# Will this change to a Trainium2 kernel pass its check?

The kernel runs 3 model parts in a row (gemma, jetmoe, whisper) on the 8 cores of one Trainium2 chip. It is written with Tile and Bass and kept as a source tree under src/, which a build step joins into one file. The check builds it, runs it in the instruction-level simulator with the race detector on, and compares the outputs with a reference. The source before the change passes.

## The change

~~~diff
--- a/src/common/order.py
+++ b/src/common/order.py
@@ -35,15 +35,12 @@
     def __init__(self, k, units, needs):
         self.k, self.units, self.needs = k, units, needs
         self.evacuate, self.pending = None, ""
-        self.loads = []
-    def run(self, names, load=True):
+    def run(self, names):
         for name in names.split():
             assert not self.pending or not self.needs(name, self.pending), (name, self.pending)
             after = self.units.pop(name)()
             self.settle()
             self.evacuate, self.pending = after, name
-            if self.loads and load:
-                self.k.stream.behind([self.loads.pop(0)], self.k.last)
     def settle(self):
         if self.evacuate:
             self.evacuate()
--- a/src/jetmoe/dispatch.py
+++ b/src/jetmoe/dispatch.py
@@ -28,10 +28,11 @@
     return SUMS.one(k.bank[k.map.banks("gathered") :], j)
 def gather_tile(k, b):
     for j in range(ND):
-        k.nc.tensor.matmul(
+        last = k.nc.tensor.matmul(
             gather_place(k, j), x_blocks(k, b)[:, j, :], k.pick[:, b, :],
             start=b == 0 and j % PER_BANK == 0, stop=b == TB - 1, skip_group_check=True,
         )
+    return last
 def slot_scales_prepare(k, b):
     parts = [part[:, b : b + 1] for part in k.rs_parts]
     split(k.nc, *parts, k.rstd[:, b : b + 1])
--- a/src/jetmoe/order.py
+++ b/src/jetmoe/order.py
@@ -75,8 +75,9 @@
         slot_scales(k, earlier)
     last_bank(k)
     k.tc.mark_branch_hint_location(FALL_BACK, "LikelyTaken", [PE, DVE, POOL])
-    gather_tile(k, TB - 1)
+    last = gather_tile(k, TB - 1)
     keep_own_rows(k, TB - 1)
+    return last
 def last_scale(k):
     sum_squares(k, TB - 1)
     scale_tile(k, TB - 1)
--- a/src/jetmoe/routed.py
+++ b/src/jetmoe/routed.py
@@ -44,19 +44,20 @@
 def head(banks):
     return [(j, f) for b in range(banks) for j in range(HEAD) for f in range(PER_BANK * b, min(PER_BANK * (b + 1), NF))]
 def gate_projection(k, p):
-    cut, rows, wait = 6 * PER_BANK, HEAD + 1, k.nc.tensor.wait_ge
-    order = head(6) + [(HEAD, f) for f in range(cut)]
+    cut, rows, wait = 6 * PER_BANK, HEAD + 2, k.nc.tensor.wait_ge
+    order = head(6) + [(j, f) for j in range(HEAD, rows) for f in range(cut)]
     for fs in (range(cut, NF - 1), (NF - 1,)):
         order += [(j, f) for j in range(rows) for f in fs]
     order += [(j, f) for j in range(rows, ND) for f in range(NF)]
+    def last_tile():
+        for _ in shared_products(k, TB - 1):
+            pass
+        k.last_shared.then_inc(p.tile3, 1)
     def turn_all():
         slot_scales(k, TB - 1)
         wait(p.tile3, 3)
         shared_turn(k).then_inc(p.tile3, 1)
-    for _ in shared_products(k, TB - 1):
-        pass
-    k.last_shared.then_inc(p.tile3, 1)
-    before = {(HEAD, 0): turn_all, (0, cut): lambda: wait(p.slots, 1), (0, NF - 1): lambda: wait(p.tile3, 5)}
+    before = {(HEAD, 0): last_tile, (0, cut): turn_all, (0, NF - 1): lambda: wait(p.tile3, 5)}
     Projection(k, p, 0).run(order, before)
 def gate_banks():
     for b in range(N_BANKS):
--- a/src/schedule.py
+++ b/src/schedule.py
@@ -16,10 +16,9 @@
 )
 from src.jetmoe.plan import place_gates, place_x as place_x_jetmoe
 from src.whisper.config import D as D_WHISPER
-from src.whisper.loads import load_first, load_qkv
+from src.whisper.loads import load_first, load_rest
 from src.whisper.order import (
-    before_x, cross_half, early_units, first_norm, first_residual, late_keys, mlp_half as whisper_mlp, queries,
-    self_attention,
+    before_x, cross_half, early_units, first_norm, first_residual, mlp_half as whisper_mlp, queries, self_attention,
 )
 from src.whisper.plan import open_exchange, place_first, place_late, place_middle, place_small, place_x
 def gemma(g, j):
@@ -61,12 +60,11 @@
     registers(j)
     sum_parts(g, 3)
     share_tile(j, 1, lambda: share(g, 3, "z"))
+    take_tile(j, 2)
     output_columns(g, 3)
-    take_tile(j, 2)
     scale_tile(j, 2)
     share_tile(j, 2, lambda: hand_on(3))
-    feed(j, 10, g.ex_out.last_send)
-    last_tile(j)
+    feed(j, 10, last_tile(j))
     for t in range(NT):
         store_gemma(g, t)
     end_gemma(g)
@@ -94,10 +92,9 @@
     for i in range(len(BATCHES)):
         finish_batch(j, i, hand_on)
         if i == 1:
-            load_qkv(w, j.ex.last_send)
+            load_rest(w, j.ex.last_send)
     early_units(w, "K01 K10 T20 T21 K11")
     end(j)
-    late_keys(w)
 def whisper(j, w):
     open_exchange(w)
     place_small(w)
--- a/src/whisper/layer_norm.py
+++ b/src/whisper/layer_norm.py
@@ -7,7 +7,7 @@
     nc, tile = k.nc, k.map.tile
     st = tile("keep", "ln1_st", [T, 3, 6], F32)
     for n, (lo, hi) in enumerate(CHUNKS):
-        arrived = nc.vector.bn_stats(out=st[:, n, :], in_=k.x[:, lo:hi])
+        nc.vector.bn_stats(out=st[:, n, :], in_=k.x[:, lo:hi])
     mv = tile("keep", "ln1_mv", [T, 2], F32)
     nc.vector.bn_aggr(out=mv[:], in_=st[:])
     rstd = tile("keep", "ln1_rstd", [T, 1], F32)
@@ -16,7 +16,6 @@
         nc.vector.tensor_scalar(
             out=k.xn[:, cols], in0=k.x[:, cols], scalar1=mv[:, 0:1], scalar2=rstd[:], op0=ALU.subtract, op1=ALU.mult
         )
-    return arrived
 def ln1_transpose(k):
     pt = k.map.bank("hT", [P, 6, T], BF16)
     pt2 = k.map.bank("hT", [P, 4, T], BF16, turn=1)
--- a/src/whisper/loads.py
+++ b/src/whisper/loads.py
@@ -1,5 +1,4 @@
-from src.common.stream import Load, as_row, by_partition, by_tile, whole
-from src.whisper.config import NK, NM
+from src.common.stream import Load, as_row, by_partition, by_tile, in_steps, whole
 def vectors(k):
     first = [(k.rowsA[n : n + 1], s) for n, s in enumerate(("g_a", "b_a"))]
     first += [(k.b_qkv[:, n], "b_" + s) for n, s in enumerate("qkv")] + [(k.b_ck[:], "b_ck")]
@@ -14,27 +13,20 @@
 def load_first(k):
     keys = [mem(k, 0), *halves(k.w_ck, by_partition(k.ins["w_ck"])), mem(k, 1), mem(k, 2)]
     k.stream.section("whisper_first", [vectors(k)[0], *keys])
-def load_qkv(k, after):
-    w_qkv = [whole(w, by_partition(k.ins["w_" + s])) for w, s in zip(k.w_qkv, "qkv")]
-    k.stream.section("whisper_qkv", [*w_qkv, mem(k, 3)], after=after)
-def load_second(k, after):
-    wo = k.ins["w_o"][:, :].rearrange("(i r) c -> r i c", r=320)
-    mid = k.ins["w_o"][:, :].rearrange("(i r) c -> i r c", r=320)[:, 128:192].rearrange("i (s q) c -> i s (q c)", q=2)
-    full = Load([k.w_oO], [(k.w_oO[:, 0::2], wo[0:128]), (k.w_oO[:, 1::2], wo[192:320])])
-    middle = Load([k.w_oC], [(k.w_oC[:].rearrange("p q c -> p (q c)"), mid)])
-    up_bias = Load([k.b_up], [(k.b_up[:], as_row(k.ins["b_up"]))])
-    k.stream.section("whisper_second", [vectors(k)[1], full, middle, up_bias], after=after, window=(3, 3))
-def middle_loads(k):
-    w_cq = whole(k.w_cq, by_partition(k.ins["w_cq"]))
-    groups = [mem(k, 4), w_cq, mem(k, 5)], halves(k.w_cv, by_partition(k.ins["w_cv"]))
-    return [[piece for load in group for piece in load.pieces] for group in groups]
-def late_loads(k):
+def load_rest(k, after):
     ins = k.ins
-    wco = ins["w_co"][:, :].rearrange("(i r) c -> r i c", r=320)
-    wup = by_partition(ins["w_up"])
-    wd = by_partition(ins["w_down"])
-    co = [(k.w_coO[:, 0::2], wco[0:128]), (k.w_coO[:, 1::2], wco[192:320]), (k.w_coC[:], wco[128:192])]
-    up = [(k.w_up[:, a : a + 1], wup[:, a : a + 1]) for a in range(NK)]
-    down = [(k.w_down[:, m, lo : lo + 640], wd[:, m, lo : lo + 640]) for m in range(NM) for lo in (0, 640)]
-    return co + up + down
+    def by_pair(name):
+        return ins[name][:, :].rearrange("(i r) c -> r i c", r=320)
+    def outer(tile, name):
+        rows = by_pair(name)
+        return Load([tile], [(tile[:, 0::2], rows[0:128]), (tile[:, 1::2], rows[192:320])])
+    w_qkv = [whole(w, by_partition(ins["w_" + s])) for w, s in zip(k.w_qkv, "qkv")]
+    middle = ins["w_o"][:, :].rearrange("(i r) c -> i r c", r=320)[:, 128:192].rearrange("i (s q) c -> i s (q c)", q=2)
+    w_o = [outer(k.w_oO, "w_o"), Load([k.w_oC], [(k.w_oC[:].rearrange("p q c -> p (q c)"), middle)])]
+    w_cv = halves(k.w_cv, by_partition(ins["w_cv"]))
+    w_co = [outer(k.w_coO, "w_co"), Load([k.w_coC], [(k.w_coC[:], by_pair("w_co")[128:192])])]
+    up_bias = Load([k.b_up], [(k.b_up[:], as_row(ins["b_up"]))])
+    mlp = [in_steps(k.w_up, by_partition(ins["w_up"]), 2), in_steps(k.w_down, by_partition(ins["w_down"]), 1)]
+    loads = [*w_qkv, mem(k, 3), vectors(k)[1], mem(k, 4), mem(k, 5), *w_o, whole(k.w_cq, by_partition(ins["w_cq"]))]
+    k.stream.section("whisper_rest", [*loads, *w_cv, *w_co, up_bias, *mlp], after=after)
 
--- a/src/whisper/order.py
+++ b/src/whisper/order.py
@@ -9,7 +9,6 @@
 )
 from src.whisper.cross_kv import kv_units, reads, swap_k, swap_v
 from src.whisper.layer_norm import ln1_normalize, ln1_transpose
-from src.whisper.loads import late_loads, load_second, middle_loads
 from src.whisper.mlp import (
     down, exchange_partials, final_residual, fold_up, gather_output, mlp, reduce_columns, store,
 )
@@ -23,18 +22,14 @@
     constants(k)
     core_registers(k)
     k.bg = Background(k, kv_units(k), reads)
-    k.late = late_loads(k)
-    k.middle = middle_loads(k)
     feature_columns(k, k.rowsA, k.lnA, k.map.bank("ln_rows", [P, NK, 2]))()
     qkv_bias(k)
 def early_units(k, names):
     k.bg.run(names)
     k.bg.settle()
-def late_keys(k):
-    k.stream.behind([piece for pieces in k.middle for piece in pieces], k.last)
 def first_norm(k):
     k.mem_banks, k.kv_banks = "memT", "kv"
-    load_second(k, ln1_normalize(k))
+    ln1_normalize(k)
     k.warm(3, 4)
     ln1_transpose(k)
     k.warm(4, 4)
@@ -47,7 +42,6 @@
     project_qkv(k, 2)
 def self_attention(k):
     run = k.bg.run
-    k.bg.loads += k.late
     self_transposes(k)
     run("K20 T30 T31")
     self_scores(k, 0)
@@ -89,15 +83,15 @@
     spread_cq(k)
     bg.run("V10 V11 V20")
     cross_q(k)
-    bg.run("V21", load=False)
+    bg.run("V21")
     swap_cq(k)
     cross_q_tiles(k)
     bg.settle()
     swap_v(k, 0, 3)
     k.kv_banks = "kv_last"
     k.res2 = residual(k, "residual2", k.x1f, 5, 2, "res2", more=6)
-def value(k, f, load=True):
-    k.bg.run("V%d0 V%d1" % (f, f), load=load)
+def value(k, f):
+    k.bg.run("V%d0 V%d1" % (f, f))
     k.bg.settle()
     swap_v(k, f, f + 1)
 def scores(k):
@@ -108,9 +102,9 @@
     cross_scores(k, 1)
     cross_softmax(k, 1)
     k.nc.scalar.preload_act_table_set("gelu_apprx_tanh_and_others")
-    value(k, 4, load=False)
+    value(k, 4)
     cross_norm(k, 0)
-    value(k, 5, load=False)
+    value(k, 5)
 def mix(k):
     for j, g in ((0, 0), (1, 0), (0, 1), (1, 1)):
         cross_transpose(k, j, g)
@@ -126,7 +120,6 @@
     fold_up(k, (0, 1, 2))
     co_projection(k, lambda: k.warm(2, 3))
     fold_up(k, (3, 4))
-    k.stream.behind(k.bg.loads, k.sums_sent)
     final_residual(k)
     k.warm(4, 6)
 def cross_half(k):
~~~

## Review

The diff moves the last tile's shared_products and turn_all to other places in gate_projection and changes which call feeds the whisper stream. Which lines of src increment or wait on tile3, slots and last_shared, and where are gather_tile, slot_scales, shared_products and in_steps defined or called?

~~~text
$ grep -rnE 'tile3|p\.slots|slots\b|last_shared|shared_products|shared_turn|gather_tile|slot_scales|last_tile|load_qkv|load_second|in_steps|\.behind\(|def feed|feed\(|HEAD\b' src
src/jetmoe/dispatch.py:29:def gather_tile(k, b):
src/jetmoe/dispatch.py:35:def slot_scales_prepare(k, b):
src/jetmoe/dispatch.py:40:def slot_scales_place(k):
src/jetmoe/dispatch.py:42:def slot_scales(k, b):
src/jetmoe/dispatch.py:43:    out = slot_scales_place(k)
src/jetmoe/dispatch.py:48:def take_slot_scales(k):
src/jetmoe/dispatch.py:49:    return copy(k.nc, DVE, k.slot_rstd[:], slot_scales_place(k))
src/jetmoe/down.py:76:    slots = k.ring.holding(2 * N_PIECES, 2 * N_PIECES + len(DOWN))
src/jetmoe/down.py:77:    done[p.rows[N_GROUPS - 1], 2] += [k.yw, k.const.ident, k.hid, *k.bank, *slots]
src/jetmoe/down.py:80:    slots = k.ring.holding(2 * N_PIECES, 2 * N_PIECES + START)
src/jetmoe/down.py:81:    done = {(p.descending, 1): [k.hid, *k.bank, *slots], (p.sent, 2): [k.s_send, k.hs_all, k.wsd]}
src/jetmoe/config.py:34:HEAD = 3
src/jetmoe/route.py:40:def number_slots(k):
src/jetmoe/route.py:73:    k.n_slots, k.overflows = load_values(k, k.starts[0:1, E : E + 2], engines, 0, CAP, CLAMPED)
src/jetmoe/shared.py:8:def shared_products(k, b):
src/jetmoe/shared.py:14:    k.last_shared = accumulate(k.nc, out, pairs[half:], first=False)
src/jetmoe/shared.py:28:    bank = k.bank[k.map.banks("shared_turned")][:].bitcast(BF16).rearrange("p (a b q) -> p a b q", a=2, b=TB)
src/jetmoe/shared.py:30:def shared_turn(k):
src/jetmoe/order.py:7:    evacuate_gathered, gather_tile, norm_scale, slot_scales, slot_scales_prepare, sum_squares,
src/jetmoe/order.py:13:    add_slots, last_bank, open_exchange, open_hidden, place_early, place_experts, place_ring, place_routed, place_rows,
src/jetmoe/order.py:17:    count_routed, load_lengths, load_window_starts, make_tables, number_slots, owner_totals, pick_mine,
src/jetmoe/order.py:21:from src.jetmoe.shared import shared_activate, shared_gather, shared_products, shared_rows_exchange
src/jetmoe/order.py:27:def feed(k, end, after=None):
src/jetmoe/order.py:28:    add_slots(k, min(end, RING + ONCE))
src/jetmoe/order.py:41:    number_slots(k)
src/jetmoe/order.py:60:    gather_tile(k, b)
src/jetmoe/order.py:65:    slot_scales_prepare(k, b)
src/jetmoe/order.py:67:    steps = shared_products(k, b)
src/jetmoe/order.py:73:def last_tile(k):
src/jetmoe/order.py:75:        slot_scales(k, earlier)
src/jetmoe/order.py:78:    gather_tile(k, TB - 1)
src/jetmoe/plan.py:41:def add_slots(k, end):
src/jetmoe/plan.py:42:    for n in range(len(k.ring.slots), end):
src/jetmoe/plan.py:43:        k.ring.slots.append(k.map.tile(f"slot{n}", f"slot{n}", [P, PIECE]))
src/jetmoe/routed.py:5:    BLOCKS_PER_PIECE, CAP, HEAD, ND, NF, N_BANKS, N_GROUPS, N_PIECES, ONCE, PER_BANK, SUMS, TB,
src/jetmoe/routed.py:7:from src.jetmoe.dispatch import slot_scales, take_slot_scales
src/jetmoe/routed.py:8:from src.jetmoe.shared import shared_activate, shared_products, shared_turn, take_turned
src/jetmoe/routed.py:11:        for name in ("started", "descending", "tile3", "slots", "scaled", "gated", "weighed", "upped", "filled", "summed", "sent"):
src/jetmoe/routed.py:45:    return [(j, f) for b in range(banks) for j in range(HEAD) for f in range(PER_BANK * b, min(PER_BANK * (b + 1), NF))]
src/jetmoe/routed.py:47:    cut, rows, wait = 6 * PER_BANK, HEAD + 1, k.nc.tensor.wait_ge
(108 lines in all)
~~~

The diff places gate_projection in src/jetmoe/routed.py, and the grep shows slot_scales and shared_products imported there, but the grep was cut at 40 lines, before any line of it showed the tile3 waits, in_steps, load_second or the behind calls. What runs on each engine around tile3 and slots, and in what order do the banks fill and drain?

~~~text
$ cat -n src/jetmoe/routed.py | sed -n '1,80p'
1	from src.common.ring import Blocks, Signals
2	from src.common.steps import critical, step
3	from src.common.types import AF, ALU, P
4	from src.jetmoe.config import (
5	    BLOCKS_PER_PIECE, CAP, HEAD, ND, NF, N_BANKS, N_GROUPS, N_PIECES, ONCE, PER_BANK, SUMS, TB,
6	)
7	from src.jetmoe.dispatch import slot_scales, take_slot_scales
8	from src.jetmoe.shared import shared_activate, shared_products, shared_turn, take_turned
9	class Pipeline:
10	    def __init__(self, k):
11	        for name in ("started", "descending", "tile3", "slots", "scaled", "gated", "weighed", "upped", "filled", "summed", "sent"):
12	            setattr(self, name, k.sems.one(name))
13	        for name in ("full", "cut", "turned", "rows"):
14	            setattr(self, name, k.sems.many(name, N_GROUPS))
15	        self.freed = k.ring.freed
16	        self.signal = Signals()
17	def slots_matmul(k, out, lhsT, rhs, first, **how):
18	    if first:
19	        return k.nc.tensor.matmul(out, lhsT, rhs, skip_group_check=True, **how)
20	    reg = k.shape_reg
21	    return k.nc.tensor.matmul(
22	        out.shape_from_register(reg), lhsT, rhs.shape_from_register(reg), skip_group_check=True, **how
23	    )
24	class Projection:
25	    def __init__(self, k, p, phase):
26	        self.k, self.p, self.phase = k, p, phase
27	        self.blocks = Blocks(k.ring, k.nc.tensor, phase * N_PIECES, N_PIECES, BLOCKS_PER_PIECE)
28	    def run(self, order, before=()):
29	        k, p, phase = self.k, self.p, self.phase
30	        before = dict(before)
31	        for j, f in order:
32	            w = self.blocks.at(j * NF + f, P)
33	            before.pop((j, f), lambda: None)()
34	            b, slot = divmod(f, PER_BANK)
35	            mm = slots_matmul(
36	                k, SUMS.one(k.bank, f), w, k.hT[:, j, :],
37	                first=j == 0, start=j == 0 and slot == 0, stop=j == ND - 1,
38	            )
39	            sems = [p.started] if (phase, j, f) == (1, 0, 0) else []
40	            if j == ND - 1 and (slot == PER_BANK - 1 or f == NF - 1):
41	                sems.append(p.filled)
42	            p.signal(mm, *sems, *self.blocks.used(j * NF + f))
43	        assert not before
44	def head(banks):
45	    return [(j, f) for b in range(banks) for j in range(HEAD) for f in range(PER_BANK * b, min(PER_BANK * (b + 1), NF))]
46	def gate_projection(k, p):
47	    cut, rows, wait = 6 * PER_BANK, HEAD + 1, k.nc.tensor.wait_ge
48	    order = head(6) + [(HEAD, f) for f in range(cut)]
49	    for fs in (range(cut, NF - 1), (NF - 1,)):
50	        order += [(j, f) for j in range(rows) for f in fs]
51	    order += [(j, f) for j in range(rows, ND) for f in range(NF)]
52	    def turn_all():
53	        slot_scales(k, TB - 1)
54	        wait(p.tile3, 3)
55	        shared_turn(k).then_inc(p.tile3, 1)
56	    for _ in shared_products(k, TB - 1):
57	        pass
58	    k.last_shared.then_inc(p.tile3, 1)
59	    before = {(HEAD, 0): turn_all, (0, cut): lambda: wait(p.slots, 1), (0, NF - 1): lambda: wait(p.tile3, 5)}
60	    Projection(k, p, 0).run(order, before)
61	def gate_banks():
62	    for b in range(N_BANKS):
63	        yield b, slice(PER_BANK * b, min(PER_BANK * (b + 1), NF))
64	def slot_scale(k, n):
65	    return k.slot_rstd[:].rearrange("p (f s) -> p f s", f=1).to_broadcast([P, n, CAP])
66	def activate_gate(k, p):
67	    nc, mult = k.nc, ALU.mult
68	    for b, fs in gate_banks():
69	        n = fs.stop - fs.start
70	        src, sg, scale = SUMS.of_bank(k.bank[b], n), k.sg[:, fs, :], slot_scale(k, n)
71	        waits = [(p.slots, 1), (p.filled, b + 1)]
72	        step(nc.vector, waits, lambda: nc.vector.tensor_tensor(sg, src, scale, mult), p.scaled)
73	        step(nc.scalar, [(p.scaled, b + 1)], lambda: nc.scalar.activation(sg, sg, AF.Silu), p.gated)
74	    for b, fs in gate_banks():
75	        sg, scale = k.sg[:, fs, :], slot_scale(k, fs.stop - fs.start)
76	        step(nc.vector, [(p.gated, b + 1)], lambda: nc.vector.tensor_tensor(sg, sg, scale, mult), p.weighed)
77	def multiply_up(k, p):
78	    for b, fs in gate_banks():
79	        src, dst, sg = SUMS.of_bank(k.bank[b], fs.stop - fs.start), k.hid[:, fs, :], k.sg[:, fs, :]
80	        waits = [(p.weighed, b + 1), (p.filled, N_BANKS + b + 1)]
~~~

Lines 46-60 show turn_all at (HEAD, 0) before the change; the diff puts it at (0, cut), replacing the PE wait on p.slots 1. Hazards: the drained slot-scale place overwritten by (0, cut), the shared place overwritten, tile3 counts 3 and 5 met differently, ring slots freed late. From p.slots at line 71: who increments tile3 and slots, and after which waits?

~~~text
$ cat -n src/jetmoe/routed.py | sed -n '80,140p'
80	        waits = [(p.weighed, b + 1), (p.filled, N_BANKS + b + 1)]
81	        step(k.nc.vector, waits, lambda: k.nc.vector.tensor_tensor(dst, src, sg, ALU.mult), p.upped)
82	def gate_section(k, p):
83	    nc = k.nc
84	    slots = k.ring.holding(0, N_PIECES)
85	    used = [k.hsT, *k.hs, k.sg_shared, k.rstd, k.const.ident, k.sg, k.hT, k.slot_rstd, *k.bank]
86	    used += [k.rs_wide[-1], k.pick, k.ws, k.x_main, k.x_rest]
87	    with critical(k, "gate", {(p.tile3, 5): used + slots}):
88	        k.shape_reg = nc.tensor.shape_register(0)
89	        nc.tensor.move_shape([k.shape_reg], [[(1, k.n_slots)]])
90	        gate_projection(k, p)
91	        shared_activate(k, TB - 1, p.tile3)
92	        step(nc.scalar, [(p.tile3, 4)], lambda: take_turned(k), p.tile3)
93	        step(nc.vector, [(p.tile3, 4)], lambda: take_slot_scales(k), p.slots)
94	        activate_gate(k, p)
95	def up_section(k, p):
96	    freed = {(0, PER_BANK * b): lambda b=b: k.nc.tensor.wait_ge(p.scaled, b + 1) for b in range(N_BANKS)}
97	    slots, once = k.ring.holding(N_PIECES + ONCE, 2 * N_PIECES), k.ring.holding(N_PIECES, N_PIECES + ONCE)
98	    done = {(p.started, 1): [k.hid, *k.bank, *slots], (p.upped, N_BANKS): [k.sg, k.hT, *once]}
99	    with critical(k, "up", done):
100	        Projection(k, p, 1).run(head(N_BANKS) + [(j, f) for j in range(HEAD, ND) for f in range(NF)], freed)
101	        multiply_up(k, p)
~~~

The first grep put gather_tile at dispatch.py 29, slot_scales at 42 and take_slot_scales at 48; the lines of routed.py printed so far call the last two without showing a place. Which PSUM bank and columns do slot_scales and take_slot_scales use?

~~~text
$ cat -n src/jetmoe/dispatch.py | sed -n '1,60p'
1	import concourse.bass as bass
2	from src.common.handover import Turned
3	from src.common.matmul import copy, evacuate_scaled
4	from src.common.norms import rsqrt, square_sum
5	from src.common.spread import split
6	from src.common.types import ACT, ALU, DVE, P
7	from src.jetmoe.config import CAP, COLS, D, EPS, MAIN, ND, N_MAIN, PER_BANK, STRIDE, SUMS, TB
8	def input_columns(k, block, t, own):
9	    for tile in k.x_send[t % 2]:
10	        block.release(tile)
11	    sources = [lambda j: own[:, j:MAIN:2], lambda j: own[:, bass.ds(k.rest_at + j, (COLS - MAIN) // 2, 2)]]
12	    Turned(k, block, k.g_own, "outT", t).send(sources, k.x_send[t % 2], (k.x_main[:, t], k.x_rest[:, t]))
13	def turned_blocks(k, tokens):
14	    main = [k.x_main[:, tokens, n // 2, n % 2, :] for n in range(N_MAIN)]
15	    return main + [k.x_rest[:, tokens, j, :] for j in range(ND - N_MAIN)]
16	def sum_squares(k, b):
17	    junk = k.map.tile("junk", f"junk{len(k.junk)}", [P, D])
18	    k.junk.append(junk)
19	    square_sum(k.nc, k.x[b], k.ssq[:, b : b + 1], junk[:])
20	    k.map.free("junk")
21	def norm_scale(k, b):
22	    col = slice(b, b + 1)
23	    k.nc.vector.tensor_scalar(k.mean[:, col], k.ssq[:, col], 1.0 / D, EPS, ALU.mult, ALU.add)
24	    rsqrt(k, k.rstd[:, col], k.mean[:, col])
25	def x_blocks(k, b):
26	    return k.x[b].rearrange("p (q j) -> p j q", j=ND)
27	def gather_place(k, j):
28	    return SUMS.one(k.bank[k.map.banks("gathered") :], j)
29	def gather_tile(k, b):
30	    for j in range(ND):
31	        k.nc.tensor.matmul(
32	            gather_place(k, j), x_blocks(k, b)[:, j, :], k.pick[:, b, :],
33	            start=b == 0 and j % PER_BANK == 0, stop=b == TB - 1, skip_group_check=True,
34	        )
35	def slot_scales_prepare(k, b):
36	    parts = [part[:, b : b + 1] for part in k.rs_parts]
37	    split(k.nc, *parts, k.rstd[:, b : b + 1])
38	    for n, part in enumerate(parts):
39	        copy(k.nc, DVE, k.rs_wide[b][:, n], part.to_broadcast([P, P]))
40	def slot_scales_place(k):
41	    return k.bank[6][:, 2 * STRIDE : 2 * STRIDE + CAP]
42	def slot_scales(k, b):
43	    out = slot_scales_place(k)
44	    for n in range(2):
45	        k.nc.tensor.matmul(
46	            out, k.rs_wide[b][:, n], k.pick[:, b, :], start=False, stop=(b, n) == (TB - 1, 1), skip_group_check=True
47	        )
48	def take_slot_scales(k):
49	    return copy(k.nc, DVE, k.slot_rstd[:], slot_scales_place(k))
50	def evacuate_gathered(k, numbers):
51	    banks = k.bank[k.map.banks("gathered") :]
52	    for n in numbers:
53	        js = slice(PER_BANK * n, min(PER_BANK * (n + 1), ND))
54	        src = SUMS.of_bank(banks[n], js.stop - js.start)
55	        if n % 2 == 0:
56	            gains = k.gT[:, js].rearrange("p (j s) -> p j s", s=1).to_broadcast(src.shape)
57	            k.nc.vector.tensor_tensor(k.hT[:, js, :], src, gains, ALU.mult)
58	        else:
59	            moves = [(k.hT[:, j, :], gather_place(k, j), j) for j in range(js.start, js.stop)]
60	            evacuate_scaled(k.nc, ACT, moves, k.gT)
~~~

Line 41 puts the slot scales in bank 6 from column 2*STRIDE; line 93 has vector read them after tile3 4, and line 59's slots wait disappears. Open hazards: that bank overwritten, the shared place, and the load order. From the import at dispatch.py line 7: what are PER_BANK, NF and STRIDE, and which f lands on bank 6 at that column?

~~~text
$ cat -n src/jetmoe/config.py | sed -n '1,50p'
1	from src.common.matmul import Accumulators
2	from src.common.plan import BANKS
3	from src.common.types import EIGHT, N_CORES, P
4	T = 512
5	TB = T // P
6	D = 2048
7	ND = D // P
8	COLS = 288
9	MAIN = 256
10	N_MAIN = 2 * (D // COLS)
11	E = 8
12	F = 2816
13	NF = F // P
14	FS = 1408
15	FSL = FS // N_CORES
16	FSA, FSB = P, FSL - P
17	FSJ = FSL // 16
18	DSL = D // N_CORES
19	OWN = T // N_CORES
20	QOWN = OWN // TB
21	EPS = 1e-5
22	CAP = 168
23	WIN = 32
24	STRIDE = 170
25	PER_BANK = 3
26	SUMS = Accumulators(PER_BANK, CAP, STRIDE)
27	N_BANKS = 8
28	UNIT = 2048
29	PIECE = 2 * UNIT
30	N_PIECES = ND * F // PIECE
31	BLOCKS_PER_PIECE = PIECE // P
32	RING = 11
33	ONCE = 2
34	HEAD = 3
35	GROUPS = ((0, 6), (6, 6), (12, 2), (14, 2))
36	N_GROUPS = len(GROUPS)
37	DOWN_BANKS = ((0, 3), (3, 3), (6, 3), (9, 3), (12, 2), (14, 2))
38	CUT_BANKS, TURN_BANKS, SUM_BANKS = (BANKS["jetmoe"][name] for name in ("cut", "turned", "sums"))
39	BATCHES = ((0,), (1,), (2, 3))
40	IN_SBUF = (2, 4, 8)
41	DOWN = (
42	    [(r, 2, 0, 16) for r in range(0, 10, 2)]
43	    + [(r, 4, 0, 6) for r in range(10, 22, 4)]
44	    + [(10, 3, 6, 10), (13, 3, 6, 10)]
45	    + [(16, 3, 6, 6), (19, 3, 6, 6)]
46	    + [(16, 3, 12, 4), (19, 2, 12, 4), (21, 1, 12, 4)]
47	)
48	COMPLETE = (7, 11, 14, 14)
49	SEND_BEHIND = 2 * N_PIECES + COMPLETE[0] + 1
50	def input_shard_spec():
~~~

The import of shared_products and shared_turn at routed.py line 8 leads to shared.py. With last_tile moved behind head(6) to (HEAD, 0), which banks do shared_products and shared_turn write, and which steps of shared_activate raise tile3?

~~~text
$ cat -n src/jetmoe/shared.py | sed -n '1,55p'
1	from src.common.matmul import accumulate, copy, turn
2	from src.common.steps import step
3	from src.common.types import ACT, AF, ALU, BF16, N_CORES, P, ts
4	from src.jetmoe.config import DSL, FSA, FSB, FSJ, FSL, OWN, TB
5	from src.jetmoe.dispatch import turned_blocks
6	def shared_bank(k, b):
7	    return k.bank[k.map.banks("shared")[b]]
8	def shared_products(k, b):
9	    out = shared_bank(k, b)[:, 0 : 2 * FSL].rearrange("p (n f) -> p n f", n=2)
10	    pairs = [(x, k.ws[:, :, n, :]) for n, x in enumerate(turned_blocks(k, b))]
11	    half = len(pairs) // 2
12	    accumulate(k.nc, out, pairs[:half], last=False)
13	    yield
14	    k.last_shared = accumulate(k.nc, out, pairs[half:], first=False)
15	def shared_activate(k, b, sem=None):
16	    nc, bank = k.nc, shared_bank(k, b)
17	    rs, sg, hs = k.rstd[:, b : b + 1], k.sg_shared, k.hs[b]
18	    def by_block(ap):
19	        return ap.rearrange("p (i j) -> p j i", j=FSJ)
20	    def activate():
21	        return nc.scalar.activation(sg[:], bank[:, 0:FSL], AF.Silu, scale=rs)
22	    def multiply():
23	        out, up = hs[:].rearrange("p (j i) -> p j i", j=FSJ), by_block(bank[:, FSL : 2 * FSL])
24	        return nc.vector.scalar_tensor_tensor(out, up, rs, by_block(sg[:]), ALU.mult, ALU.mult)
25	    step(nc.scalar, [(sem, 1)] if sem else [], activate, sem)
26	    step(nc.vector, [(sem, 2)] if sem else [], multiply, sem)
27	def turned_places(k):
28	    bank = k.bank[k.map.banks("shared_turned")][:].bitcast(BF16).rearrange("p (a b q) -> p a b q", a=2, b=TB)
29	    return bank[:, 0], bank[0:FSB, 1]
30	def shared_turn(k):
31	    for place, f in zip(turned_places(k), (slice(0, FSA), slice(FSA, FSL))):
32	        last = turn(k.nc, k.const.ident, [(place[:, b, :], hs[:, f]) for b, hs in enumerate(k.hs)])
33	    return last
34	def take_turned(k):
35	    for a, (place, rows) in enumerate(zip(turned_places(k), (FSA, FSB))):
36	        last = copy(k.nc, ACT, k.hsT[0:rows, a, :].rearrange("p (b q) -> p b q", b=TB), place)
37	    return last
38	def shared_gather(k):
39	    nj = P // 16
40	    return [
41	        k.ex_hidden.everyone(
42	            k.hs_all[:, js, :], src, tracked=True, repeat="R (j i) f -> S (R i) j f", sizes={"j": js.stop - js.start}
43	        )
44	        for src, js in ((k.hsT[:, 0, :], slice(0, nj)), (k.hsT[0:FSB, 1, :], slice(nj, FSJ)))
45	    ]
46	def shared_down_banks(k):
47	    return [k.bank[n] for n in k.map.banks("shared_rows")]
48	def shared_down_products(k, p):
49	    for b in range(TB):
50	        place = shared_down_banks(k)[b // 2][:, ts(b % 2, DSL)]
51	        for j in range(FSJ):
52	            mm = k.nc.tensor.matmul(
53	                place, k.hs_all[:, j, ts(b, P)], k.wsd[:, j, :], start=j == 0, stop=j == FSJ - 1, skip_group_check=True
54	            )
55	            p.signal(mm, *[p.summed] * (j == FSJ - 1))
~~~

With cut = 18, f = 20 lies in bank 6 at column 340, the columns of the slot scales; with line 59's slots wait gone, no line printed makes PE wait for vector's read before it. The bank numbers of shared and shared_turned are unprinted. From config line 38: which bank numbers does BANKS jetmoe give, and which memory does common/plan.py give the whisper load tiles?

~~~text
$ grep -rnE 'shared|gathered|last_bank|"cut"|BANKS|w_(co|up|down|cv|cq|o)' src/common/plan.py
3:N_BANKS = 8
46:    "shared": _at(_GEMMA, "mixT", 0, 16896),
76:    "load3": _at(_JETMOE, "shared", 8192, 6400),
77:    "w_mid": _at(_JETMOE, "shared", 14592, 13056),
80:    "w_up": _at(_JETMOE, "slot1", 0, 18432),
82:    "w_down": _at(_JETMOE, "slot4", 0, 15872),
93:BANKS = {
115:        "w_up": (5, 3),
117:        "w_up_section": (1, 3, 5),
125:        "all": tuple(range(N_BANKS)),
126:        "shared": (0, 0, 0, 7),
127:        "shared_turned": 7,
128:        "shared_rows": (6, 7),
129:        "gathered": 1,
130:        "cut": ({"vector": 0, "scalar": 1}, {"vector": 2, "scalar": 3}, {"vector": 4}, {"scalar": 5}),
~~~

The import of Blocks and Signals at routed.py line 1 leads to common/ring.py; config gives 32 blocks in a piece, and rows = 5 makes blocks (4, 0) to (4, 7) of piece 2 run before (0, cut). Does used signal a piece by its last block index, or by a count of blocks, and can at block on the ring?

~~~text
$ cat -n src/common/ring.py | sed -n '1,80p'
1	from dataclasses import dataclass
2	@dataclass
3	class Feed:
4	    ring: "Ring"
5	    first: int
6	    sources: list
7	    def listed(self):
8	        return self.ring.holding(self.first, self.first + len(self.sources))
9	    def load(self, sync):
10	        ring = self.ring
11	        for i, (src, shape) in enumerate(self.sources, self.first):
12	            slot, turn = ring.place(i)
13	            if turn:
14	                sync.wait_ge(ring.freed, ring.before(i) + 1)
15	            size = 1
16	            for extent in shape:
17	                size *= extent
18	            dst = ring.slots[slot][:, 0:size]
19	            if len(shape) == 2:
20	                dst = dst.rearrange("p (a d) -> p a d", a=shape[0])
21	            sync.dma_start(out=dst, in_=src).then_inc(ring.fed[slot], 16)
22	class Ring:
23	    def __init__(self, sems, count, once=0):
24	        self.count, self.first, self.slots = count, count + once, []
25	        self.fed = sems.many("fed", count + once)
26	        self.freed = sems.one("freed")
27	    def place(self, i):
28	        if i < self.first:
29	            return i, 0
30	        turn, slot = divmod(i - self.first, self.count)
31	        return slot, turn + 1
32	    def before(self, i):
33	        slot, turn = self.place(i)
34	        return slot if turn == 1 else i - self.count
35	    def holding(self, first, end):
36	        return [self.slots[n] for n in dict.fromkeys(self.place(i)[0] for i in range(first, end))]
37	    def feed(self, first, sources):
38	        return Feed(self, first, sources)
39	    def take(self, engine, i):
40	        slot, turn = self.place(i)
41	        engine.wait_ge(self.fed[slot], 16 * (turn + 1))
42	        return self.slots[slot]
43	class Signals:
44	    def __init__(self):
45	        self.owed = []
46	    def __call__(self, instruction, *sems):
47	        queue = [*self.owed, *sems]
48	        if queue:
49	            instruction.then_inc(queue[0], 1)
50	        self.owed = queue[1:]
51	class Blocks:
52	    def __init__(self, ring, engine, first, count, per_piece):
53	        self.ring, self.engine, self.first, self.per_piece = ring, engine, first, per_piece
54	        self.left, self.pieces = [per_piece] * count, []
55	    def at(self, n, width):
56	        i, at = divmod(n, self.per_piece)
57	        while len(self.pieces) <= i:
58	            self.pieces.append(self.ring.take(self.engine, self.first + len(self.pieces)))
59	        return self.pieces[i][:, at * width : (at + 1) * width]
60	    def used(self, n):
61	        i = n // self.per_piece
62	        self.left[i] -= 1
63	        return [] if self.left[i] else [self.ring.freed]
~~~

Blocks.used counts blocks left in a piece and Blocks.at waits only on fed, so neither orders vector's read. BANKS puts shared tile 3 and shared_turned in bank 7, so neither lies in bank 6, where the slots wait had guarded vector's read. The load hazard remains: in common/stream.py named by the diff's loads hunk, what order and waits do section and in_steps give?

~~~text
$ cat -n src/common/stream.py | sed -n '1,80p'
1	from dataclasses import dataclass
2	from src.common.order import start_after
3	from src.common.steps import critical
4	from src.common.types import P
5	N_SEMS = 24
6	@dataclass
7	class Load:
8	    tiles: list
9	    pieces: list
10	def by_partition(ap):
11	    rest = " ".join("abc"[: len(ap.shape) - 1])
12	    return ap.rearrange(f"(p k) {rest} -> p k {rest}", p=P)
13	def by_tile(ap):
14	    rest = " ".join("abc"[: len(ap.shape) - 1])
15	    return ap.rearrange(f"(t p) {rest} -> p t {rest}", p=P)
16	def as_row(ap):
17	    return ap.rearrange("(o n) -> o n", o=1)
18	def in_steps(tile, src, step):
19	    return Load([tile], [(tile[:, i : i + step], src[:, i : i + step]) for i in range(0, tile.shape[1], step)])
20	def whole(tile, src):
21	    return Load([tile], [(tile[:], src)])
22	class Stream:
23	    def __init__(self, tc, sems):
24	        self.tc, self.nc, self.sems = tc, tc.nc, sems
25	        self.turns = sems.many("load", N_SEMS)
26	        self.began = sems.one("stream_began")
27	        self.turn = 0
28	    def _listed(self, load, counts, done):
29	        for dst, src in load.pieces:
30	            sem = self.turns[self.turn % N_SEMS]
31	            self.turn += 1
32	            counts[sem] = counts.get(sem, 0) + 16
33	            done.setdefault((sem, counts[sem]), []).extend(load.tiles)
34	            yield sem, counts[sem], dst, src
35	    def section(self, name, loads, after=None, window=None):
36	        counts, done, queue = {}, {}, []
37	        for load in loads:
38	            if isinstance(load, Load):
39	                queue.extend(self._listed(load, counts, done))
40	            else:
41	                done.setdefault((self.began, 1), []).extend(load.listed())
42	                queue.append(load)
43	        sync, landed = self.nc.sync, []
44	        with critical(self, name, done) as section:
45	            if after is not None:
46	                start_after(self.tc, section, after)
47	            if (self.began, 1) in done:
48	                sync.nop().then_inc(self.began, 1)
49	            for item in queue:
50	                if not isinstance(item, tuple):
51	                    item.load(sync)
52	                    continue
53	                sem, value, dst, src = item
54	                if window and len(landed) >= max(window):
55	                    sync.wait_ge(*landed[-window[1]])
56	                if len(landed) >= N_SEMS:
57	                    sync.wait_ge(*landed[-N_SEMS])
58	                sync.dma_start(out=dst, in_=src).then_inc(sem, 16)
59	                landed.append((sem, value))
60	    def behind(self, pieces, earlier):
61	        for n, (dst, src) in enumerate(pieces):
62	            load = self.nc.sync.dma_start(out=dst, in_=src)
63	            if n == 0:
64	                start_after(self.tc, load.ins, earlier)
65	    def aside(self, engine, pieces):
66	        for dst, src in pieces:
67	            engine.dma_start(out=dst, in_=src)
~~~

The first grep showed feed at order.py line 27 and last_tile at line 73 of src/jetmoe/order.py, with their bodies printed only in part; the diff now passes last_tile(j) as the after of feed. What does feed order behind that instruction?

~~~text
$ cat -n src/jetmoe/order.py | sed -n '24,103p'
24	    load_shared(k)
25	    k.pieces, k.fed = weight_pieces(k.ins), 0
26	    place_ring(k)
27	def feed(k, end, after=None):
28	    add_slots(k, min(end, RING + ONCE))
29	    load_ring(k, k.fed, end, after)
30	    k.fed = end
31	def first_part(k):
32	    place_early(k)
33	    load_own_gates(k)
34	    rest = by_core(k, PE, k.nc.tensor, {"rest_at": lambda r: MAIN if r < N_CORES - 1 else 0})
35	    k.rest_at = rest["rest_at"]
36	    k.nc.scalar.preload_act_table(AF.Silu)
37	    make_tables(k)
38	    overflow_limits(k)
39	    count_routed(k)
40	def second_part(k):
41	    number_slots(k)
42	    pick_mine(k)
43	    owner_totals(k)
44	def third_part(k):
45	    window_starts(k)
46	    owned_products(k)
47	    overflow_counts(k)
48	    owned_positions(k)
49	    weigh_rows(k)
50	def fourth_part(k):
51	    overflow_flag(k)
52	    weigh_turn(k)
53	def registers(k):
54	    load_lengths(k)
55	    k.map.free("route")
56	def begin_start(k):
57	    place_start(k)
58	    k.warm = Warm(k, make_zeros(k, "zeros"), lambda bank: k.bank[bank])
59	def take_tile(k, b):
60	    gather_tile(k, b)
61	    sum_squares(k, b)
62	    keep_own_rows(k, b)
63	def scale_tile(k, b):
64	    norm_scale(k, b)
65	    slot_scales_prepare(k, b)
66	def share_tile(k, b, meanwhile=lambda: None):
67	    steps = shared_products(k, b)
68	    run(steps, 1)
69	    meanwhile()
70	    run(steps)
71	    shared_activate(k, b)
72	FALL_BACK = "fall_back"
73	def last_tile(k):
74	    for earlier in range(TB - 1):
75	        slot_scales(k, earlier)
76	    last_bank(k)
77	    k.tc.mark_branch_hint_location(FALL_BACK, "LikelyTaken", [PE, DVE, POOL])
78	    gather_tile(k, TB - 1)
79	    keep_own_rows(k, TB - 1)
80	def last_scale(k):
81	    sum_squares(k, TB - 1)
82	    scale_tile(k, TB - 1)
83	def fall_back(k):
84	    with k.tc.If(k.overflows > 0, label=FALL_BACK):
85	        last_scale(k)
86	        dense(k)
87	def projections(k, *hand_over):
88	    evacuate_gathered(k, (0, 1, 2, 4))
89	    last_scale(k)
90	    evacuate_gathered(k, (3, 5))
91	    place_experts(k)
92	    k.p = Pipeline(k)
93	    open_hidden(k)
94	    gate_section(k, k.p)
95	    k.hs_arrivals = shared_gather(k)
96	    load_window_starts(k)
97	    place_routed(k)
98	    up_section(k, k.p)
99	    k.map.free("sg", "hs")
100	    place_send(k)
101	    place_rows(k)
102	    open_exchange(k, *hand_over)
103	def start_rows(k):
~~~

feed passes after to load_ring, whose body is unprinted, so its wait stays open; section issues its pieces on sync in order with at most 24 outstanding. load_rest loads into k.w_up, k.w_coO and others, and is called after finish_batch for i == 1. From the schedule hunk: in what order do place_late, before_x and load_rest run, and are those tiles placed by then?

~~~text
$ cat -n src/schedule.py | sed -n '45,124p'
45	    down_tile(g, 1, hand_on)
46	    second_part(j)
47	    down_tile(g, 2, hand_on)
48	    third_part(j)
49	    down_tile(g, 3, hand_on, lambda: fourth_part(j))
50	    g.map.free("wd", "hid")
51	    g.ex_out.release(g.part[0])
52	    g.map.free("part0")
53	    begin_start(j)
54	    take_tile(j, 0)
55	    scale_tile(j, 0)
56	    share_tile(j, 0)
57	    output_columns(g, 2)
58	    take_tile(j, 1)
59	    hand_on(2)
60	    scale_tile(j, 1)
61	    registers(j)
62	    sum_parts(g, 3)
63	    share_tile(j, 1, lambda: share(g, 3, "z"))
64	    output_columns(g, 3)
65	    take_tile(j, 2)
66	    scale_tile(j, 2)
67	    share_tile(j, 2, lambda: hand_on(3))
68	    feed(j, 10, g.ex_out.last_send)
69	    last_tile(j)
70	    for t in range(NT):
71	        store_gemma(g, t)
72	    end_gemma(g)
73	def jetmoe(g, j, w):
74	    g.map.free("rows")
75	    fall_back(j)
76	    j.map.free("keep", "temp")
77	    feed(j, len(j.pieces))
78	    place_x(w)
79	    projections(j, w.x_landing)
80	def jetmoe_to_whisper(j, w):
81	    def hand_on(k, i):
82	        cols = batch_columns(i)
83	        n = min(cols.stop, D_WHISPER) - cols.start
84	        if n > 0:
85	            to_everyone(k.ex, w.x_landing, slice(cols.start, cols.start + n), k.near[i][0:OWN:TB, 0, 0:n])
86	    start_rows(j)
87	    place_first(w)
88	    load_first(w)
89	    rows(j)
90	    place_middle(w)
91	    w.warm = Warm(w, j.warm.zeros)
92	    before_x(w)
93	    early_units(w, "T00 T01 k_bias T10 T11 K00")
94	    for i in range(len(BATCHES)):
95	        finish_batch(j, i, hand_on)
96	        if i == 1:
97	            load_qkv(w, j.ex.last_send)
98	    early_units(w, "K01 K10 T20 T21 K11")
99	    end(j)
100	    late_keys(w)
101	def whisper(j, w):
102	    open_exchange(w)
103	    place_small(w)
104	    place_late(w)
105	    first_norm(w)
106	    self_attention(w)
107	    first_residual(w)
108	    store(j, 0)
109	    queries(w)
110	    store(j, 1)
111	    store(j, 2)
112	    cross_half(w)
113	    whisper_mlp(w)
114	def run_program(g, j, w):
115	    gemma(g, j)
116	    gemma_to_jetmoe(g, j)
117	    jetmoe(g, j, w)
118	    jetmoe_to_whisper(j, w)
119	    whisper(j, w)
~~~

common/plan.py printed whisper regions w_up and w_down, which begin at jetmoe slot1 and slot4; which place function creates the tiles there is not printed. From the names in load_rest of the diff: in src/whisper, which lines create these tiles, and under which def do they stand?

~~~text
$ grep -rnE '^def |w_up|w_down|w_co[OC]|w_o[OC]|w_cq|w_cv|b_up|\.mem\b|rowsA|free\(' src/whisper/plan.py
4:def place_x(k):
7:def place_first(k):
15:    k.mem = [m.tile("load2", f"mem{f}", [P, D]) for f in range(4)]
17:    k.w_oO = m.tile("load3", "w_oO", [P, N_CORES, CW])
18:    k.w_oC = m.tile("load3", "w_oC", [P, 2, CW])
19:    k.rowsA = m.tile("load4", "rowsA", [2, D])
37:def place_middle(k):
39:    k.mem += [m.tile("mem", f"mem{f}", [P, D]) for f in (4, 5)]
40:    k.w_cq = m.tile("w_mid", "w_cq", [P, NK, CW])
41:    k.w_cv = [m.tile("w_mid", f"w_cv{n}", [P, 5, 320]) for n in range(2)]
42:    k.w_coO = m.tile("w_mid", "w_coO", [P, N_CORES, CW])
43:    k.w_up = m.tile("w_up", "w_up", [P, NK, UP])
44:    k.w_coC = m.tile("w_up", "w_coC", [64, 4, CW])
45:    k.b_up = m.tile("w_up", "b_up", [1, UP])
46:    k.w_down = m.tile("w_down", "w_down", [P, NM, D])
47:    k.P = [m.tile(region, f"P{j}", [120, 2 * HF]) for j, region in enumerate(("w_up", "w_down"))]
52:def place_small(k):
65:def place_late(k):
86:def open_exchange(k):
~~~

place_middle at schedule.py line 90 runs before load_rest, which replaces load_qkv of line 97, and src/whisper/plan.py lines 40-46 create w_cq, w_cv, w_coO, w_up, w_coC, b_up and w_down there, so they exist. When their old memory is released and what load_ring does with after stay unread. Does PE's unguarded write to bank 6 decide the check?

## Verdict

1. The change moves shared_products to (HEAD, 0) and turn_all to (0, cut), replacing wait(p.slots, 1); it also raises rows to 5 and merges the whisper loads.
2. config.py gives NF = 22, PER_BANK = 3, STRIDE = 170 and CAP = 168. Thus cut = 18; bank 6 holds f = 18, 19, 20; f = 20 begins at 2 * 170 = 340, exactly the slot-scale place of dispatch.py line 41.
3. Before, slot_scales ran at (HEAD, 0), and PE waited for slots 1, raised by vector's take_slot_scales (routed.py line 93), before bank 6 was started.
4. Now shared_turn raises tile3 to 4, which releases vector's read, and PE goes straight on to (0, 18), (0, 19), (0, 20). tile3 5 is awaited at f = 21 and comes from scalar's take_turned, not from vector. Blocks.at waits on fed, which orders loads only. The write of (0, 20) and vector's read of the same columns are unordered.
5. Bank 7, shared by tile 3 and shared_turned, is closed: tile3 runs 1 to 3 through shared_activate before the turn, and 5 guards f = 21.
6. Ring pieces are closed: used counts blocks, and pieces 0, 1, 2 finish in order at (0, 21), (1, 21), (3, 21).
7. Whisper tiles exist before load_rest (plan.py 37-46), but the release of their old memory and load_ring's after were not read; a cycle there stays open, weighed as less likely than step 4.

Forecast: data race.

## The check

~~~text
tile_stack_gemma_jetmoe_whisper.py: 50 modules, 3259 lines
E   concourse.bass_interp.WorkerRaceCondition: Worker process crashed during simulation: 1 (exit code 1), 4 (exit code 1), 5 (exit code 1), 6 (exit code 1), 7 (exit code 1), 8 (exit code 1)
E   Worker 1 raised bass_rust.PsumBankConflict: PSUM bank conflict (core 0): DVE READ(jetmoe_all_130_3824) and the earlier PE WRITE(jetmoe_all_130_3824) both use PSUM bank 6, partitions 0-31, and nothing orders them: the earlier instruction is PE instruction #2926 and engine DVE is only synchronized with PE instructions through #2922. Two engines may not access one 2048-byte PSUM bank within the same 32-partition quadrant at the same time, reads included and whether or not their bytes overlap (here partitions 0-127 on PE and 0-127 on DVE): the bank is one single-ported RAM per partition and the hardware does not arbitrate. On trn2 the NEFF runs to completion and NRT reports TRAINIUM_NC_ERROR_TYPE_PSUM_COLLISION (NRT_EXEC_COMPLETED_WITH_ERR, code 1004), a colliding read can return corrupted data and a colliding Activation or DVE write is mostly dropped; measured for every pairing of a PE write, an Activation read or write and a DVE read or write in one block, clean across quadrants and across banks. Order the two with a semaphore wait, or put them on different banks. (neuron-cc's sche
E   Prior Instruction I-6915 :  PE Matmult out=[dt.float32@jetmoe_all_130_3824_set:[[512, 128], [1, 168]]$shape0] in=[dt.bfloat16@jetmoe_hT_3803_set+168:[[2688, 128], [1, 168]]$shape0, dt.bfloat16@jetmoe_slot1_2342_set+1024:[[4096, 128], [1, 128]]] start_tensor_calc=False stop_tensor_calc=False tile_size=(128, 128) tile_position=(0, 0)  layer=timed_kernel
E   Current Instruction I-7190 : DVE TensorCopy wait:S[Activation_88]>=117 out=[dt.float32@jetmoe_slot_rstd_3806_set:[[168, 128], [1, 168]]] in=[dt.float32@jetmoe_all_130_3824_set+340:[[512, 128], [1, 168]]]  update:S[slots]++1 layer=timed_kernel
E   Prior WRITE AP: PhysicalAccessPattern(ap=[[512, 128], [1, 109]], offset=0, dtype=dt.float32, dynamic_ap_info=None, memref='jetmoe_all_130_3824', memsetref='jetmoe_all_130_3824_set', shape_register=None, bass_ap=None)
E   Current READ AP: PhysicalAccessPattern(ap=[[512, 128], [1, 168]], offset=340, dtype=dt.float32, dynamic_ap_info=None, memref='jetmoe_all_130_3824', memsetref='jetmoe_all_130_3824_set', shape_register=None, bass_ap=None)
E   Prior Instruction Traceback:
E     File "test_sim_stack_gemma_jetmoe_whisper.py", line 1161, in test_tile_stack_gemma_jetmoe_whisper
E       _rtest()
E     File "test_sim_stack_gemma_jetmoe_whisper.py", line 867, in test_tile_stack_gemma_jetmoe_whisper
E       _ret = tile_stack_gemma_jetmoe_whisper_kernel(tc, ins, outs)
E     File "src/main.py:17, in tile_stack_gemma_jetmoe_whisper_kernel
E       schedule__run_program(*layers)
E     File "src/schedule.py:114, in schedule__run_program
E       schedule__jetmoe(g, j, w)
E     File "src/schedule.py:77, in schedule__jetmoe
E       jetmoe_order__projections(j, w.x_landing)
E     File "src/jetmoe/order.py:95, in jetmoe_order__projections
E       jetmoe_routed__gate_section(k, k.p)
E     File "src/jetmoe/routed.py:91, in jetmoe_routed__gate_section
E       jetmoe_routed__gate_projection(k, p)
E     File "src/jetmoe/routed.py:61, in jetmoe_routed__gate_projection
E       jetmoe_routed__Projection(k, p, 0).run(order, before)
E     File "src/jetmoe/routed.py:35, in run
E       mm = jetmoe_routed__slots_matmul(
E     File "src/jetmoe/routed.py:21, in jetmoe_routed__slots_matmul
E       return k.nc.tensor.matmul(
E   Current Instruction Traceback:
E     File "test_sim_stack_gemma_jetmoe_whisper.py", line 1161, in test_tile_stack_gemma_jetmoe_whisper
E       _rtest()
E     File "test_sim_stack_gemma_jetmoe_whisper.py", line 867, in test_tile_stack_gemma_jetmoe_whisper
E       _ret = tile_stack_gemma_jetmoe_whisper_kernel(tc, ins, outs)
E     File "src/main.py:17, in tile_stack_gemma_jetmoe_whisper_kernel
E       schedule__run_program(*layers)
E     File "src/schedule.py:114, in schedule__run_program
E       schedule__jetmoe(g, j, w)
E     File "src/schedule.py:77, in schedule__jetmoe
E       jetmoe_order__projections(j, w.x_landing)
E     File "src/jetmoe/order.py:95, in jetmoe_order__projections
E       jetmoe_routed__gate_section(k, k.p)
...
E       return common_matmul__copy(k.nc, common_types__DVE, k.slot_rstd[:], jetmoe_dispatch__slot_scales_place(k))
E     File "src/common/matmul.py:14, in common_matmul__copy
E       return nc.vector.tensor_copy(out, in_) if engine == common_types__DVE else nc.scalar.copy(out=out, in_=in_)
E   (The other workers' errors are in this exception's `raised`, and on stderr.)
1 failed
~~~

## Finding the cause

The run answered that PE's write does decide it: vector's slot-scale read from column 340 of bank 6 meets an unordered PE write there at column 0, with slot1 offset 1024. That offset is block 8 of piece 1, block 40 = 1 * 22 + 18, so (1, 18). Does turning at (HEAD + 1, 0) with the slots wait restored at (0, cut) pass?

The message names PSUM bank 6: vector's copy of the slot scales to slot_rstd (routed.py line 93) and an earlier PE matmul of the gate projection at offset 0, block (1, 18), with vector synchronized with PE through #2922 and the write #2926. The change calls turn_all at (0, cut), and its dictionary entry there displaced the wait on p.slots. shared_turn raises tile3 to 4, which releases vector's copy, and PE proceeds at once to f = 18 to 20, all in bank 6 because cut = 6 * 3 = 18. The later wait for tile3 5 stands at f = 21 and is met by scalar's take_turned, so it does not order vector's copy. The matmuls therefore start and fill the bank while vector may be reading it.

~~~diff
--- a/src/jetmoe/routed.py
+++ b/src/jetmoe/routed.py
@@ -57,7 +57,8 @@
         slot_scales(k, TB - 1)
         wait(p.tile3, 3)
         shared_turn(k).then_inc(p.tile3, 1)
-    before = {(HEAD, 0): last_tile, (0, cut): turn_all, (0, NF - 1): lambda: wait(p.tile3, 5)}
+    before = {(HEAD, 0): last_tile, (HEAD + 1, 0): turn_all}
+    before |= {(0, cut): lambda: wait(p.slots, 1), (0, NF - 1): lambda: wait(p.tile3, 5)}
     Projection(k, p, 0).run(order, before)
 def gate_banks():
     for b in range(N_BANKS):
~~~

The check likely passes. PE does the last shared tile at (HEAD, 0), the turn at (HEAD + 1, 0), then eighteen matmuls of row 4 while vector copies the slot scales, and waits for slots 1 before bank 6 starts. The merged whisper loads were built without refusal but not run to the end, so a later fault there is possible.

~~~text
tile_stack_gemma_jetmoe_whisper.py: 50 modules, 3260 lines
Relative error of output 0 in the simulator: 7.934e-03
Relative error of output 1 in the simulator: 8.977e-03
Relative error of output 2 in the simulator: 1.010e-02
1 passed
~~~

## Why

In src/jetmoe/routed.py the change entered turn_all at (0, cut) in place of PE's wait for slots 1. Vector's copy of the slot scales from bank 6 waits for tile3 4, which shared_turn raises, while PE goes on from that turn to f = 18 to 20 in bank 6 without waiting for the copy. The tile3 wait at f = 21 is completed by scalar's take_turned. The failing run bears this out with PsumBankConflict on bank 6: PE's write of block (1, 18) and vector's read, with nothing ordering them. The patch moved turn_all to (HEAD + 1, 0) and restored the slots wait together, so the runs do not isolate either. Before the change and in the passing version, PE waited for vector's slots increment before gate matmuls entered bank 6; the failing version did not.

Read before the verdict: src/jetmoe/routed.py:1-80, src/jetmoe/routed.py:80-140, src/jetmoe/dispatch.py:1-60, src/jetmoe/config.py:1-50, src/jetmoe/shared.py:1-55, src/common/ring.py:1-80, src/common/stream.py:1-80, src/jetmoe/order.py:24-103, src/schedule.py:45-124.
